# Will this change to a Trainium2 kernel pass its check?

The kernel runs 3 model parts in a row (whispe, codegen350, persimmon) on the 8 cores of one Trainium2 chip. It is written with Tile and Bass and kept as a source tree under src/, which a build step joins into one file. The check builds it, runs it in the instruction-level simulator with the race detector on, and compares the outputs with a reference. The source before the change passes.

## The change

~~~diff
--- a/src/common/consts.py
+++ b/src/common/consts.py
@@ -4,21 +4,21 @@
 EARLY = 4
 SEMS = ("c_pool", "c_early", "c_load", "c_vec", "c_vec2", "c_sel")
 IDENT, FILLED, SHAPED = 2, 12, 19
-def _vector(k, name, parts, cols, first, sem):
+def _vector(k, queue, name, parts, cols, first, sem):
     src = k.ins[name].rearrange("(h p k) -> p h k", h=parts, p=128)
     dst = k.t["vb"][:, first:first + parts * cols].rearrange("p (h k) -> p h k", h=parts)
-    k.sp.dma_start(dst, src).then_inc(k.s[sem], 16)
-def _row(k, dst, name, sem):
-    k.sp.dma_start(k.t[dst][:], k.ins[name].rearrange("(o n) -> o n", o=1)).then_inc(k.s[sem], 16)
-def sp_early(k):
+    queue.dma_start(dst, src).then_inc(k.s[sem], 16)
+def _row(k, queue, dst, name, sem):
+    queue.dma_start(k.t[dst][:], k.ins[name].rearrange("(o n) -> o n", o=1)).then_inc(k.s[sem], 16)
+def act_early(k):
     for v in VECTORS[:EARLY]:
-        _vector(k, *v, "c_early")
-    _row(k, "bv", "whispe_b_v", "c_early")
+        _vector(k, k.act, *v, "c_early")
+    _row(k, k.act, "bv", "whispe_b_v", "c_early")
 def sp_late(k):
     for v in VECTORS[EARLY:]:
-        _vector(k, *v, "c_load")
+        _vector(k, k.sp, *v, "c_load")
     for dst, name in (("bo", "whispe_b_o"), ("bd1", "whispe_b_down"), ("bd2", "codegen350_b_down"), ("bd3", "persimmon_b_down")):
-        _row(k, dst, name, "c_load")
+        _row(k, k.sp, dst, name, "c_load")
     for name in ("cos", "sin"):
         k.sp.dma_start(k.t[name][:], k.ins["codegen350_" + name].rearrange("(p m) d -> p m d", p=128)).then_inc(k.s["c_load"], 16)
 LOADED = 16 * (len(VECTORS) - EARLY + 6)
--- a/src/common/exchange.py
+++ b/src/common/exchange.py
@@ -1,4 +1,7 @@
 ALL_LANDED = 16
+def hello(k):
+    k.pool.wait_ge(k.s["c_pool"], 4)
+    gather(k, "hello", k.t["hello"][:], k.t["ones"][:, 0:16])
 def gather(k, name, dst, src, local="sent"):
     k.pool.remote_dma_broadcast_einops(dst, src, remote_sem=k.s["r_" + name], local_sem=k.s[local], repeat="R p f -> S p R f")
 def deal(k, name, dst, src):
--- a/src/common/plan.py
+++ b/src/common/plan.py
@@ -14,6 +14,7 @@
     "vb": Place(_C + 2208, (128, 104), BF),
     "vf": Place(_C + 2432, (128, 104), F32),
     "bv": Place(_C + 2880, (1, 128), BF),
+    "hello": Place(_C + 3456, (128, 8, 16), BF),
     "cos": Place(_C + 3136, (128, 4, 16), BF),
     "sin": Place(_C + 3264, (128, 4, 16), BF),
     "bo": Place(_C + 4 * KB, (1, 1024), BF),
--- a/src/common/stream.py
+++ b/src/common/stream.py
@@ -16,11 +16,11 @@
                 at += out[name].bytes
         assert at <= WEIGHTS + SLOT * (n % SLOTS + 1), n
     return out
-def issue(k, loads, n):
-    load = loads[n]
+def issue(k, loads, n, queue=None):
+    load, queue = loads[n], queue or k.sp
     for name, value in load.credit:
-        k.sp.wait_ge(k.s[name], value)
+        queue.wait_ge(k.s[name], value)
     for name, to, source, pattern, sizes, cut, _ in load.parts:
         view = k.ins[source].rearrange(pattern, **sizes)
-        k.sp.dma_start(k.t[name][to], view[cut]).then_inc(k.s[f"w{n % SLOTS}"], 16)
+        queue.dma_start(k.t[name][to], view[cut]).then_inc(k.s[f"w{n % SLOTS}"], 16)
 
--- a/src/schedule/common.py
+++ b/src/schedule/common.py
@@ -17,7 +17,7 @@
 from src.whispe import qkv as q1
 LOCAL = RING + PARTS + ("sent", "end1", "end2", "end3") + consts.SEMS + ownnorm.SEMS + mlp.SEMS
 LOCAL += n1.SEMS + fold.SEMS + q1.SEMS + a1.SEMS + o1.SEMS + f1.SEMS + tb.SEMS + q2.SEMS + a2.SEMS + f2.SEMS + u3.SEMS + f3.SEMS
-REMOTE = o1.REMOTE + m1.REMOTE + f1.REMOTE + q2.REMOTE + m2.REMOTE + f2.REMOTE + u3.REMOTE + d3.REMOTE + f3.REMOTE
+REMOTE = ("r_hello",) + o1.REMOTE + m1.REMOTE + f1.REMOTE + q2.REMOTE + m2.REMOTE + f2.REMOTE + u3.REMOTE + d3.REMOTE + f3.REMOTE
 HAND2 = ownnorm.Own(2, (0, 64), (6, 7), (2, 3), "y0", "own2", "ln")
 def end(k, name):
     for engine in (k.pe, k.act, k.dve, k.pool):
--- a/src/schedule/ends.py
+++ b/src/schedule/ends.py
@@ -17,7 +17,8 @@
     done |= {(k.s["w8"], 16): [t["wu30"][:]], (k.s["w9"], 16): [t["wu31"][:]], (k.s["w0"], 64): [t["wu32"][:]], (k.s["w1"], 32): [t["wu33"][:]]}
     done |= {(k.s["w2"], 32): [t["wd30"][:]], (k.s["w3"], 32): [t["wd31"][:]], (k.s["w4"], 32): [t["wd32"][:]], (k.s["w5"], 64): [t["wo2"][:]]}
     done |= _parts(k, {0: 32, 1: 32, 2: 32, 3: 32})
-    done |= {(k.s["sent"], 16 * 9): [t["y0"][:], t["own2"][:]]}
+    done |= {(k.s["sent"], 16 * 10): [t["y0"][:], t["own2"][:]]}
+    done |= {(k.s["r_hello"], 16): [t["hello"][:]]}
     done |= {(k.s["r_y00"], 16): [k.d["y00"][:, :]], (k.s["r_y01"], 16): [k.d["y01"][:, :]]}
     return done
 def second(k):
--- a/src/schedule/first.py
+++ b/src/schedule/first.py
@@ -3,7 +3,7 @@
 from src.codegen350 import mlp as m2
 from src.codegen350 import qkv as q2
 from src.codegen350 import tables as tb
-from src.common import consts, mlp, stream, warm
+from src.common import consts, exchange, mlp, stream, warm
 from src.common import ownnorm as own
 from src.common import softmax as sm
 from src.schedule.common import HAND2, end
@@ -15,22 +15,18 @@
 from src.whispe import outproj as o1
 from src.whispe import qkv as q1
 def sp(k, loads):
-    for m in (0, 1, 2):
+    for m in range(6):
         n1.sp_tokens(k, m)
-    stream.issue(k, loads, 0)
-    n1.sp_tokens(k, 3)
-    consts.sp_early(k)
-    for m in (4, 5):
-        n1.sp_tokens(k, m)
-    o1.sp_own_rows(k)
     for n in (1, 2, 3, 4):
         stream.issue(k, loads, n)
+    o1.sp_own_rows(k)
     consts.sp_late(k)
     for n in range(5, 15):
         stream.issue(k, loads, n)
 def pool(k):
     consts.pool_ident(k)
     consts.pool_fill(k)
+    exchange.hello(k)
     for m in range(6):
         n1.pool_rstd(k, m)
     consts.pool_shape(k)
@@ -61,26 +57,28 @@
     n1.dve_moments(k, 1)
     n1.dve_scale(k, 0)
     n1.dve_moments(k, 2)
+    n1.dve_moments(k, 3)
+    n1.lift(k, 1)
     consts.dve_early(k)
     fold.dve(k)
-    n1.dve_scale(k, 2)
-    for m in (3, 4):
-        n1.dve_moments(k, m)
-    n1.dve_scale(k, 4)
+    n1.dve_moments(k, 4)
+    n1.lift(k, 3)
     n1.dve_moments(k, 5)
     consts.dve_sel(k)
-    for g in (0, 1):
-        q1.dve_values(k, g)
+    n1.dve_scale(k, 5)
+    q1.dve_values(k, 0)
+    n1.lift(k, 5)
+    q1.dve_values(k, 1)
     a1.dve(k)
     u0, u1 = o1.NORM
     own.dve_stats(k, u0)
     own.dve_moments(k, u0)
     own.dve_scale(k, u0)
+    own.dve_lift(k, u0)
+    o1.dve_low(k, 0)
     own.dve_stats(k, u1)
     own.dve_moments(k, u1)
-    own.dve_lift(k, u0)
     own.dve_scale(k, u1)
-    o1.dve_low(k, 0)
     own.dve_lift(k, u1)
     o1.dve_low(k, 1)
     tb.dve_tables(k)
@@ -103,25 +101,25 @@
     a2.dve(k)
     for q in (6, 7):
         mlp.dve_part(k, q, m2.PIECES[q][1][1])
-def act(k):
+def act(k, loads):
+    stream.issue(k, loads, 0, k.act)
+    consts.act_early(k)
     n1.act_scale(k, 1)
-    n1.act_lift(k, 0)
-    n1.act_lift(k, 1)
+    n1.lift(k, 0)
+    n1.act_scale(k, 2)
+    n1.lift(k, 2)
     fold.act(k)
-    n1.act_lift(k, 2)
     n1.act_scale(k, 3)
-    n1.act_lift(k, 3)
+    n1.act_scale(k, 4)
     q1.act_evacuate(k, 0)
-    n1.act_scale(k, 5)
-    n1.act_lift(k, 4)
-    n1.act_lift(k, 5)
+    n1.lift(k, 4)
     q1.act_evacuate(k, 1)
     a1.act(k)
     u0, u1 = o1.NORM
     own.act_keep(k, u0)
     own.act_scale(k, u0)
+    own.act_lift(k, u0)
     own.act_keep(k, u1)
-    own.act_lift(k, u0)
     own.act_scale(k, u1)
     own.act_lift(k, u1)
     tb.act_turned(k)
@@ -159,8 +157,10 @@
     n1.pe_turn(k, 3)
     q1.pe(k, 0)
     n1.pe_turn(k, 4)
+    q1.pe_values(k, 0)
     n1.pe_turn(k, 5)
     q1.pe(k, 1)
+    q1.pe_values(k, 1)
     warm.pe(k, 6, 0)
     a1.pe(k)
     o1.pe(k, 0)
@@ -235,7 +235,7 @@
 def emit(k, loads):
     sp(k, loads)
     pool(k)
-    act(k)
+    act(k, loads)
     dve(k)
     pe(k)
     end(k, "end1")
--- a/src/whispe/config.py
+++ b/src/whispe/config.py
@@ -1,5 +1,8 @@
 T, BLOCKS = 768, 3
 TILES = 6
+GROUPS = ((0, 4), (4, 6))
+ON_DVE = (0, 5)
+LIFT_DVE = (1, 3, 5)
 OWN = (64, 32)
 ROWS = ((0, 64), (64, 96))
 _ALL = slice(None)
--- a/src/whispe/norm_in.py
+++ b/src/whispe/norm_in.py
@@ -1,5 +1,8 @@
 from src.common.types import ACT, ALU, BF, EPS
-SEMS = tuple(f"x{m}" for m in range(6)) + ("n1_st", "n1_ag", "n1_ve", "n1_pw", "n1_nb", "n1_even", "n1_odd", "n1_tp", "n1_ev")
+from src.whispe.config import LIFT_DVE, ON_DVE
+SEMS = tuple(f"x{m}" for m in range(6)) + ("n1_st", "n1_ag", "n1_ve", "n1_pw", "n1_nb", "n1_sd", "n1_sa", "n1_tp", "n1_la", "n1_ld")
+ACT_TILES = tuple(m for m in range(6) if m not in ON_DVE)
+LIFT_ACT = tuple(m for m in range(6) if m not in LIFT_DVE)
 def sp_tokens(k, m):
     x = k.ins["whispe_x"].rearrange("(m p) d -> m p d", p=128)
     k.sp.dma_start(k.t[f"x{m}"][:], x[m]).then_inc(k.s[f"x{m}"], 16)
@@ -18,7 +21,7 @@
         k.pool.wait_ge(k.s["c_pool"], 3)
     k.pool.wait_ge(k.s["n1_ve"], m + 1)
     k.pool.tensor_tensor(rs[:, m:m + 1], ve[:, m:m + 1], k.t["half"][:, 0:1], ALU.pow).then_inc(k.s["n1_pw"], 1)
-    if m % 2:
+    if m not in ON_DVE:
         k.pool.wait_ge(k.s["n1_pw"], m + 1)
         k.pool.tensor_scalar(nb[:, m:m + 1], mv[:, m, 0:1], rs[:, m:m + 1], -1.0, ALU.mult, ALU.mult).then_inc(k.s["n1_nb"], 1)
 def dve_scale(k, m):
@@ -26,25 +29,36 @@
     if m >= 3:
         k.dve.wait_ge(k.s["n1_tp"], m - 2)
     mean, rs = k.t["n1_mv"][:, m, 0:1], k.t["n1_rs"][:, m:m + 1]
-    k.dve.tensor_scalar(k.t[f"n{m % 3}"][:], k.t[f"x{m}"][:], mean, rs, ALU.subtract, ALU.mult).then_inc(k.s["n1_even"], 1)
+    k.dve.tensor_scalar(k.t[f"n{m % 3}"][:], k.t[f"x{m}"][:], mean, rs, ALU.subtract, ALU.mult).then_inc(k.s["n1_sd"], 1)
 def act_scale(k, m):
-    k.act.wait_ge(k.s["n1_nb"], m // 2 + 1)
+    k.act.wait_ge(k.s["n1_nb"], ACT_TILES.index(m) + 1)
     if m >= 3:
         k.act.wait_ge(k.s["n1_tp"], m - 2)
     nb, rs = k.t["n1_nb"][:, m:m + 1], k.t["n1_rs"][:, m:m + 1]
-    k.act.activation(k.t[f"n{m % 3}"][:], k.t[f"x{m}"][:], ACT.Identity, bias=nb, scale=rs).then_inc(k.s["n1_odd"], 1)
+    k.act.activation(k.t[f"n{m % 3}"][:], k.t[f"x{m}"][:], ACT.Identity, bias=nb, scale=rs).then_inc(k.s["n1_sa"], 1)
+def lifted(engine, k, m):
+    if m in LIFT_DVE:
+        engine.wait_ge(k.s["n1_ld"], LIFT_DVE.index(m) + 1)
+    else:
+        engine.wait_ge(k.s["n1_la"], LIFT_ACT.index(m) + 1)
 def pe_turn(k, m):
-    k.pe.wait_ge(k.s["n1_odd" if m % 2 else "n1_even"], m // 2 + 1)
-    if m == 0:
-        k.pe.wait_ge(k.s["c_pool"], 2)
+    if m in ON_DVE:
+        k.pe.wait_ge(k.s["n1_sd"], ON_DVE.index(m) + 1)
+    else:
+        k.pe.wait_ge(k.s["n1_sa"], ACT_TILES.index(m) + 1)
     if m >= 2:
-        k.pe.wait_ge(k.s["n1_ev"], m - 1)
+        lifted(k.pe, k, m - 2)
     out, n = k.bank[m % 2][:].bitcast(BF), k.t[f"n{m % 3}"]
     for c in range(8):
         turn = k.pe.transpose(out[:, 128 * c:128 * c + 128], n[:, c::8], k.t["ident"][:])
     turn.then_inc(k.s["n1_tp"], 1)
-def act_lift(k, m):
-    k.act.wait_ge(k.s["n1_tp"], m + 1)
+def lift(k, m):
     src = k.bank[m % 2][:].bitcast(BF).rearrange("p (c t) -> p c t", c=8)
-    k.act.copy(k.t["hT"][:, :, 128 * m:128 * m + 128], src).then_inc(k.s["n1_ev"], 1)
+    out = k.t["hT"][:, :, 128 * m:128 * m + 128]
+    if m in LIFT_DVE:
+        k.dve.wait_ge(k.s["n1_tp"], m + 1)
+        k.dve.tensor_copy(out, src).then_inc(k.s["n1_ld"], 1)
+    else:
+        k.act.wait_ge(k.s["n1_tp"], m + 1)
+        k.act.copy(out, src).then_inc(k.s["n1_la"], 1)
 
--- a/src/whispe/qkv.py
+++ b/src/whispe/qkv.py
@@ -1,4 +1,5 @@
 from src.common.types import ACT
+from src.whispe.config import GROUPS
 SEMS = ("q1_mm", "q1_ev", "q1_vv", "q1_pad")
 def dve_pads(k):
     for h in (0, 1):
@@ -7,33 +8,37 @@
         k.dve.memset(k.t[f"k1{h}"][pad], 1.0).then_inc(k.s["q1_pad"], 1)
     k.dve.memset(k.t["v1"][:, :, :, 64:65], 1.0).then_inc(k.s["q1_pad"], 1)
 def pe(k, g):
-    hT, w = k.t["hT"], k.t["wf1"]
-    bq, bk, bv = (k.bank[2 + 3 * g + i] for i in range(3))
-    cols = slice(384 * g, 384 * g + 384)
-    k.pe.wait_ge(k.s["n1_ev"], 3 * g + 3)
-    for i, bank in enumerate((bq, bk)):
+    a, b = GROUPS[g]
+    k.pe.wait_ge(k.s["n1_la"], (2, 3)[g])
+    k.pe.wait_ge(k.s["n1_ld"], (2, 3)[g])
+    for i in (0, 1):
         for c in range(8):
             if g == 0 and i == 0:
                 k.pe.wait_ge(k.s["q1_wf"], c + 1)
-            mm = k.pe.matmul(bank[:, 0:384], w[:, i, c], hT[:, c, cols], start=c == 0, stop=c == 7)
+            out = k.bank[2 + 3 * g + i][:, 0:128 * (b - a)]
+            mm = k.pe.matmul(out, k.t["wf1"][:, i, c], k.t["hT"][:, c, 128 * a:128 * b], start=c == 0, stop=c == 7)
         mm.then_inc(k.s["q1_mm"], 1)
+def pe_values(k, g):
+    a, b = GROUPS[g]
     if g == 0:
         k.pe.wait_ge(k.s["q1_fb"], 3)
-    for u in range(3):
-        out, t0 = bv[:, 128 * u:128 * u + 128], 384 * g + 128 * u
+    for m in range(a, b):
+        out = k.bank[4 + 3 * g][:, 128 * (m - a):128 * (m - a) + 128]
         k.pe.matmul(out, k.t["ones"][0:1, :], k.t["vb1"][:], start=True, stop=False)
         for c in range(8):
-            mm = k.pe.matmul(out, hT[:, c, t0:t0 + 128], w[:, 2, c], start=False, stop=c == 7)
+            mm = k.pe.matmul(out, k.t["hT"][:, c, 128 * m:128 * m + 128], k.t["wf1"][:, 2, c], start=False, stop=c == 7)
     mm.then_inc(k.s["q1_mm"], 1)
 def act_evacuate(k, g):
+    a, b = GROUPS[g]
     for i, n in enumerate("qk"):
         k.act.wait_ge(k.s["q1_mm"], 3 * g + i + 1)
         bank = k.bank[2 + 3 * g + i]
         for h in (0, 1):
             r = slice(64 * h, 64 * h + 64)
-            k.act.activation(k.t[f"{n}1{h}"][r, 384 * g:384 * g + 384], bank[r, 0:384], ACT.Identity, bias=k.t["qb1"][r, i:i + 1]).then_inc(k.s["q1_ev"], 1)
+            k.act.activation(k.t[f"{n}1{h}"][r, 128 * a:128 * b], bank[r, 0:128 * (b - a)], ACT.Identity, bias=k.t["qb1"][r, i:i + 1]).then_inc(k.s["q1_ev"], 1)
 def dve_values(k, g):
+    a, b = GROUPS[g]
     k.dve.wait_ge(k.s["q1_mm"], 3 * g + 3)
-    src = k.bank[4 + 3 * g][:, 0:384].rearrange("p (t h e) -> p t h e", t=3, h=2)
-    k.dve.tensor_copy(k.t["v1"][:, 3 * g:3 * g + 3, :, 0:64], src).then_inc(k.s["q1_vv"], 1)
+    src = k.bank[4 + 3 * g][:, 0:128 * (b - a)].rearrange("p (t h e) -> p t h e", t=b - a, h=2)
+    k.dve.tensor_copy(k.t["v1"][:, a:b, :, 0:64], src).then_inc(k.s["q1_vv"], 1)
 
~~~

## Review

The change moves early loads to the Activation queue, adds a hello broadcast, and regroups norm and projection work. Question: which bytes lie around _C + 3456 in src/common/plan.py, where the change places hello?

~~~text
$ cat -n src/common/plan.py | sed -n '1,35p'
1	from src.common.arena import CONST, END, RING, Place
2	from src.common.types import BF, F32, KB
3	_C = CONST
4	PLACES = {
5	    "ident": Place(_C, (128, 128), BF),
6	    "ones": Place(_C + 256, (128, 128), BF),
7	    "sel": Place(_C + 512, (128, 176), BF),
8	    "seltmp": Place(_C + 896, (128, 16, 8), BF),
9	    "half": Place(_C + 1152, (128, 8), F32),
10	    "mask": Place(_C + 1184, (128, 128), BF),
11	    "maskT": Place(_C + 1440, (128, 128), BF),
12	    "swap": Place(_C + 1696, (128, 64, 2), BF),
13	    "spread": Place(_C + 1952, (128, 2, 2, 16, 2), BF),
14	    "vb": Place(_C + 2208, (128, 104), BF),
15	    "vf": Place(_C + 2432, (128, 104), F32),
16	    "bv": Place(_C + 2880, (1, 128), BF),
17	    "cos": Place(_C + 3136, (128, 4, 16), BF),
18	    "sin": Place(_C + 3264, (128, 4, 16), BF),
19	    "bo": Place(_C + 4 * KB, (1, 1024), BF),
20	    "bd1": Place(END - 4 * KB, (1, 1024), BF),
21	    "bd2": Place(END - 2 * KB, (1, 1024), BF),
22	    "bd3": Place(_C + 6 * KB, (1, 2048), BF),
23	    "cosT": Place(_C + 10 * KB, (32, 512), BF),
24	    "sinT": Place(_C + 11 * KB, (32, 512), BF),
25	    "ctab": Place(_C + 12 * KB, (128, 512), BF),
26	    "stab": Place(_C + 13 * KB, (128, 512), BF),
27	    "y0": Place(RING + 8 * KB, (96, 1024), BF),
28	} | {f"part{i}": Place(RING + 2 * KB * i, (128, 1024), BF) for i in range(4)}
29	VECTORS = (
30	    ("whispe_g_a", 1, 8, 0), ("whispe_b_a", 1, 8, 8), ("whispe_b_q", 1, 1, 16), ("whispe_b_k", 1, 1, 17),
31	    ("whispe_g_m", 1, 8, 18), ("whispe_b_m", 1, 8, 26), ("whispe_b_up", 1, 4, 34),
32	    ("codegen350_g_a", 1, 8, 38), ("codegen350_b_a", 1, 8, 46), ("codegen350_b_up", 1, 4, 54),
33	    ("persimmon_g_m", 2, 8, 58), ("persimmon_b_m", 2, 8, 74), ("persimmon_b_up", 1, 8, 90),
34	)
35	COL = {name: first for name, _, _, first in VECTORS}
~~~

Tile hello ends at offset 3712 (3456 plus 8 times 16 times 2), above sin ending at 3392 and below bo at 4096, within this plan. Question here: what is the order of the sp, pool and first DVE calls in src/schedule/first.py before the change?

~~~text
$ cat -n src/schedule/first.py | sed -n '1,80p'
1	from src.codegen350 import attention as a2
2	from src.codegen350 import finish as f2
3	from src.codegen350 import mlp as m2
4	from src.codegen350 import qkv as q2
5	from src.codegen350 import tables as tb
6	from src.common import consts, mlp, stream, warm
7	from src.common import ownnorm as own
8	from src.common import softmax as sm
9	from src.schedule.common import HAND2, end
10	from src.whispe import attention as a1
11	from src.whispe import finish as f1
12	from src.whispe import fold
13	from src.whispe import mlp as m1
14	from src.whispe import norm_in as n1
15	from src.whispe import outproj as o1
16	from src.whispe import qkv as q1
17	def sp(k, loads):
18	    for m in (0, 1, 2):
19	        n1.sp_tokens(k, m)
20	    stream.issue(k, loads, 0)
21	    n1.sp_tokens(k, 3)
22	    consts.sp_early(k)
23	    for m in (4, 5):
24	        n1.sp_tokens(k, m)
25	    o1.sp_own_rows(k)
26	    for n in (1, 2, 3, 4):
27	        stream.issue(k, loads, n)
28	    consts.sp_late(k)
29	    for n in range(5, 15):
30	        stream.issue(k, loads, n)
31	def pool(k):
32	    consts.pool_ident(k)
33	    consts.pool_fill(k)
34	    for m in range(6):
35	        n1.pool_rstd(k, m)
36	    consts.pool_shape(k)
37	    consts.pool_late(k)
38	    for g in (0, 1):
39	        o1.pool_deal(k, g)
40	    for g in (0, 1):
41	        own.pool_rstd(k, o1.NORM[g])
42	        if g:
43	            k.pool.wait_ge(k.s["r_e20b"], 16)
44	            own.pool_gather(k, o1.NORM[1], "e21", "hall11")
45	        else:
46	            own.pool_gather_halves(k, o1.NORM[0], "e20", "hall10")
47	    for q in range(4):
48	        mlp.pool_part(k, q, f"e3{q}", f"land1{q}")
49	    own.pool_rstd(k, HAND2)
50	    own.pool_gather_halves(k, HAND2, "e4", "hall2")
51	    k.pool.wait_ge(k.s["r_e4b"], 16)
52	    for q in (4, 5):
53	        mlp.pool_part(k, q, f"e3{q}", f"land1{q}")
54	    for g in (0, 1):
55	        f1.pool_collect(k, g)
56	    for q in (6, 7):
57	        mlp.pool_part(k, q, f"e5{m2.PIECES[q][0]}", f"land2{m2.PIECES[q][0]}")
58	def dve(k):
59	    q1.dve_pads(k)
60	    n1.dve_moments(k, 0)
61	    n1.dve_moments(k, 1)
62	    n1.dve_scale(k, 0)
63	    n1.dve_moments(k, 2)
64	    consts.dve_early(k)
65	    fold.dve(k)
66	    n1.dve_scale(k, 2)
67	    for m in (3, 4):
68	        n1.dve_moments(k, m)
69	    n1.dve_scale(k, 4)
70	    n1.dve_moments(k, 5)
71	    consts.dve_sel(k)
72	    for g in (0, 1):
73	        q1.dve_values(k, g)
74	    a1.dve(k)
75	    u0, u1 = o1.NORM
76	    own.dve_stats(k, u0)
77	    own.dve_moments(k, u0)
78	    own.dve_scale(k, u0)
79	    own.dve_stats(k, u1)
80	    own.dve_moments(k, u1)
~~~

Open hazards: ident wait removed, early loads moved, own lift order, q1 counts, hello semaphores and its landing. Next question: which pool increments make c_pool 2, 3 and 4?

~~~text
$ cat -n src/common/consts.py | sed -n '1,56p'
1	from src.common.plan import VECTORS
2	from src.common.types import ALU, AX
3	NEG = -(2.0 ** 100)
4	EARLY = 4
5	SEMS = ("c_pool", "c_early", "c_load", "c_vec", "c_vec2", "c_sel")
6	IDENT, FILLED, SHAPED = 2, 12, 19
7	def _vector(k, name, parts, cols, first, sem):
8	    src = k.ins[name].rearrange("(h p k) -> p h k", h=parts, p=128)
9	    dst = k.t["vb"][:, first:first + parts * cols].rearrange("p (h k) -> p h k", h=parts)
10	    k.sp.dma_start(dst, src).then_inc(k.s[sem], 16)
11	def _row(k, dst, name, sem):
12	    k.sp.dma_start(k.t[dst][:], k.ins[name].rearrange("(o n) -> o n", o=1)).then_inc(k.s[sem], 16)
13	def sp_early(k):
14	    for v in VECTORS[:EARLY]:
15	        _vector(k, *v, "c_early")
16	    _row(k, "bv", "whispe_b_v", "c_early")
17	def sp_late(k):
18	    for v in VECTORS[EARLY:]:
19	        _vector(k, *v, "c_load")
20	    for dst, name in (("bo", "whispe_b_o"), ("bd1", "whispe_b_down"), ("bd2", "codegen350_b_down"), ("bd3", "persimmon_b_down")):
21	        _row(k, dst, name, "c_load")
22	    for name in ("cos", "sin"):
23	        k.sp.dma_start(k.t[name][:], k.ins["codegen350_" + name].rearrange("(p m) d -> p m d", p=128)).then_inc(k.s["c_load"], 16)
24	LOADED = 16 * (len(VECTORS) - EARLY + 6)
25	def pool_ident(k):
26	    s = k.s["c_pool"]
27	    k.pool.memset(k.t["ident"][:], 1.0).then_inc(s, 1)
28	    k.pool.wait_ge(s, 1)
29	    k.pool.affine_select(k.t["ident"][:], k.t["ident"][:], [[-1, 128]], ALU.is_equal, 0.0, base=0, channel_multiplier=1).then_inc(s, 1)
30	def pool_fill(k):
31	    t, s = k.t, k.s["c_pool"]
32	    for name, value in (("half", -0.5), ("ones", 1.0), ("sel", 0.0), ("seltmp", 1.0), ("mask", 0.0), ("maskT", 0.0), ("spread", 1.0)):
33	        k.pool.memset(t[name][:], value).then_inc(s, 1)
34	    k.pool.memset(t["swap"][:, :, 0], -1.0).then_inc(s, 1)
35	    k.pool.memset(t["swap"][:, :, 1], 1.0).then_inc(s, 1)
36	    k.pool.memset(t["cosT"][:], 1.0).then_inc(s, 1)
37	def pool_shape(k):
38	    t, s = k.t, k.s["c_pool"]
39	    k.pool.wait_ge(s, FILLED)
40	    k.pool.affine_select(t["seltmp"][:], t["seltmp"][:], [[1, 16], [16, 8]], ALU.is_equal, 0.0, base=0, channel_multiplier=-1).then_inc(s, 1)
41	    for name, sign in (("mask", 1), ("maskT", -1)):
42	        k.pool.affine_select(t[name][:], t[name][:], [[-sign, 128]], ALU.is_ge, NEG, base=0, channel_multiplier=sign).then_inc(s, 1)
43	    for e in (0, 1):
44	        k.pool.affine_select(t["swap"][:, :, e], t["swap"][:, :, e], [[-2, 64]], ALU.is_equal, 0.0, base=e - 1, channel_multiplier=1).then_inc(s, 1)
45	    k.pool.affine_select(t["spread"][:, :, 0], t["spread"][:, :, 0], [[0, 2], [-1, 16], [0, 2]], ALU.is_equal, 0.0, base=0, channel_multiplier=1).then_inc(s, 1)
46	    k.pool.affine_select(t["spread"][:, :, 1], t["spread"][:, :, 1], [[0, 2], [0, 16], [0, 2]], ALU.is_equal, 0.0, base=-16, channel_multiplier=1).then_inc(s, 1)
47	def dve_early(k):
48	    k.dve.wait_ge(k.s["c_early"], 16 * (EARLY + 1))
49	    k.dve.tensor_copy(k.t["vf"][:, 0:18], k.t["vb"][:, 0:18]).then_inc(k.s["c_vec"], 1)
50	def pool_late(k):
51	    k.pool.wait_ge(k.s["c_load"], LOADED)
52	    k.pool.tensor_copy(k.t["vf"][:, 18:98], k.t["vb"][:, 18:98]).then_inc(k.s["c_vec2"], 1)
53	def dve_sel(k):
54	    k.dve.wait_ge(k.s["c_pool"], FILLED + 1)
55	    with k.nc.allow_low_precision("sums of one 1 and zeros"):
56	        k.dve.tensor_reduce(k.t["sel"][:, 80:96], k.t["seltmp"][:], AX.X, ALU.add).then_inc(k.s["c_sel"], 1)
~~~

Ident is done at c_pool 2, and ones is the 4th increment. Question here: what stands on the DVE, Activation and PE lists from line 80 of src/schedule/first.py on?

~~~text
$ cat -n src/schedule/first.py | sed -n '80,159p'
80	    own.dve_moments(k, u1)
81	    own.dve_lift(k, u0)
82	    own.dve_scale(k, u1)
83	    o1.dve_low(k, 0)
84	    own.dve_lift(k, u1)
85	    o1.dve_low(k, 1)
86	    tb.dve_tables(k)
87	    for g in (0, 1):
88	        mlp.dve_gain(k, m1.FFN[g])
89	    for q in range(4):
90	        mlp.dve_part(k, q, m1.BANKS[q][1])
91	    q2.dve_pads(k)
92	    own.dve_stats(k, HAND2)
93	    own.dve_moments(k, HAND2)
94	    own.dve_scale(k, HAND2)
95	    own.dve_lift(k, HAND2)
96	    for q in (4, 5):
97	        mlp.dve_part(k, q, m1.BANKS[q][1])
98	    mlp.dve_gain(k, m2.FFN)
99	    for n in (0, 1):
100	        q2.dve_products(k, n)
101	    q2.dve_values(k)
102	    f1.dve_rows(k)
103	    a2.dve(k)
104	    for q in (6, 7):
105	        mlp.dve_part(k, q, m2.PIECES[q][1][1])
106	def act(k):
107	    n1.act_scale(k, 1)
108	    n1.act_lift(k, 0)
109	    n1.act_lift(k, 1)
110	    fold.act(k)
111	    n1.act_lift(k, 2)
112	    n1.act_scale(k, 3)
113	    n1.act_lift(k, 3)
114	    q1.act_evacuate(k, 0)
115	    n1.act_scale(k, 5)
116	    n1.act_lift(k, 4)
117	    n1.act_lift(k, 5)
118	    q1.act_evacuate(k, 1)
119	    a1.act(k)
120	    u0, u1 = o1.NORM
121	    own.act_keep(k, u0)
122	    own.act_scale(k, u0)
123	    own.act_keep(k, u1)
124	    own.act_lift(k, u0)
125	    own.act_scale(k, u1)
126	    own.act_lift(k, u1)
127	    tb.act_turned(k)
128	    for tile in range(4):
129	        mlp.act_gelu(k, m1.FFN[0], tile)
130	    for q in range(4):
131	        mlp.act_part(k, q, m1.BANKS[q][0])
132	    for tile in range(4):
133	        mlp.act_gelu(k, m1.FFN[1], tile)
134	    own.act_keep(k, HAND2)
135	    own.act_scale(k, HAND2)
136	    own.act_lift(k, HAND2)
137	    for q in (4, 5):
138	        mlp.act_part(k, q, m1.BANKS[q][0])
139	    for n in (0, 1):
140	        q2.act_turned(k, n)
141	    q2.act_values(k)
142	    f1.act_rows(k)
143	    a2.act(k)
144	    for tile in range(4):
145	        mlp.act_gelu(k, m2.FFN, tile)
146	        sm.act_lift(k, a2.C, tile)
147	    for q in (6, 7):
148	        mlp.act_part(k, q, m2.PIECES[q][1][0])
149	def pe(k):
150	    k.pe.wait_ge(k.s["c_pool"], 12)
151	    warm.pe(k, 8, 2)
152	    n1.pe_turn(k, 0)
153	    warm.pe(k, 3, 2)
154	    n1.pe_turn(k, 1)
155	    warm.pe(k, 3, 2)
156	    fold.pe(k)
157	    n1.pe_turn(k, 2)
158	    warm.pe(k, 3, 2)
159	    n1.pe_turn(k, 3)
~~~

PE waits for c_pool 12 first (src/schedule/first.py 150), past ident's 2. The PE list begins within lines 80 to 159 of the same file. Question here: what follows from line 159 on?

~~~text
$ cat -n src/schedule/first.py | sed -n '159,238p'
159	    n1.pe_turn(k, 3)
160	    q1.pe(k, 0)
161	    n1.pe_turn(k, 4)
162	    n1.pe_turn(k, 5)
163	    q1.pe(k, 1)
164	    warm.pe(k, 6, 0)
165	    a1.pe(k)
166	    o1.pe(k, 0)
167	    o1.pe_open(k, 1)
168	    o1.pe_half(k, 1, 0)
169	    own.pe_turn(k, o1.NORM[0])
170	    o1.pe_half(k, 1, 1)
171	    k.pe.wait_ge(k.s["a1_mn"], 6)
172	    k.pe.wait_ge(k.s["a1_lf"], 6)
173	    own.pe_turn(k, o1.NORM[1])
174	    tb.pe_turn(k)
175	    warm.pe(k, 4, 3)
176	    tb.pe_spread(k)
177	    big, small = m1.FFN
178	    k.pe.wait_ge(k.s["ln_lo"], 4)
179	    k.pe.wait_ge(k.s["ln_ea"], 2)
180	    k.pe.wait_ge(k.s["ln_eb"], 2)
181	    k.pe.wait_ge(k.s["w3"], 16)
182	    for half in (0, 1):
183	        for tile in range(4):
184	            mlp.pe_up(k, big, tile, half)
185	    k.pe.wait_ge(k.s["w4"], 16)
186	    k.pe.wait_ge(k.s["ge"], 4)
187	    k.pe.wait_ge(k.s["tb_out"], 2)
188	    for q in range(4):
189	        if q >= 2:
190	            k.pe.wait_ge(k.s["da"], q - 1)
191	            k.pe.wait_ge(k.s["db"], q - 1)
192	        mlp.pe_down(k, big, q, m1.BANKS[q])
193	    for tile in range(4):
194	        mlp.pe_up(k, small, tile)
195	    f1.pe_residual(k, 0)
196	    f1.pe_sum(k, 0)
197	    k.pe.wait_ge(k.s["da"], 4)
198	    k.pe.wait_ge(k.s["db"], 4)
199	    k.pe.wait_ge(k.s["ge"], 8)
200	    mlp.pe_down(k, small, 0, m1.BANKS[4])
201	    own.pe_turn(k, HAND2)
202	    k.pe.wait_ge(k.s["da"], 5)
203	    k.pe.wait_ge(k.s["db"], 5)
204	    mlp.pe_down(k, small, 1, m1.BANKS[5])
205	    warm.pe(k, 10, 4)
206	    k.pe.wait_ge(k.s["da"], 6)
207	    k.pe.wait_ge(k.s["db"], 6)
208	    k.pe.wait_ge(k.s["w5"], 64)
209	    for half in (0, 1):
210	        q2.pe(k, half)
211	    k.pe.wait_ge(k.s["w6"], 16)
212	    mlp.pe_up(k, m2.FFN, 0)
213	    for n in (0, 1):
214	        q2.pe_rotate(k, n)
215	    q2.pe_values(k)
216	    k.pe.wait_ge(k.s["ln_na"], 3)
217	    k.pe.wait_ge(k.s["ln_nc"], 3)
218	    f1.pe_residual(k, 1)
219	    f1.pe_sum(k, 1)
220	    mlp.pe_up(k, m2.FFN, 1)
221	    a2.pe_first_scores(k)
222	    k.pe.wait_ge(k.s["y0_a"], 1)
223	    k.pe.wait_ge(k.s["y0_b"], 1)
224	    mlp.pe_up(k, m2.FFN, 2)
225	    a2.pe_block(k, 0)
226	    mlp.pe_up(k, m2.FFN, 3)
227	    a2.pe_block(k, 1)
228	    for n in range(4):
229	        a2.pe_mix(k, n)
230	    k.pe.wait_ge(k.s["w7"], 16)
231	    k.pe.wait_ge(k.s["ge"], 12)
232	    k.pe.wait_ge(k.s["a2_lf"], 4)
233	    for q in (6, 7):
234	        m2.pe_down(k, q)
235	def emit(k, loads):
236	    sp(k, loads)
237	    pool(k)
238	    act(k)
~~~

The change makes the DVE lift of the first own norm and the low part earlier, and the Activation lift too. Question here: which waits and banks do these functions in src/common/ownnorm.py use?

~~~text
$ cat -n src/common/ownnorm.py | sed -n '1,76p'
1	from typing import NamedTuple
2	from src.common.exchange import gather
3	from src.common.types import ACT, ALU, BF, EPS
4	SEMS = ("ln_x", "ln_st", "ln_ag", "ln_ve", "ln_pw", "ln_hi", "ln_nb", "ln_na", "ln_nc", "ln_tp", "ln_ea", "ln_eb", "ln_lo")
5	class Own(NamedTuple):
6	    u: int
7	    rows: tuple
8	    x: tuple
9	    turned: tuple
10	    keep: str
11	    own: str
12	    scratch: str
13	    @property
14	    def r(self):
15	        return slice(*self.rows)
16	def dve_stats(k, o):
17	    st = k.t[o.scratch + "_st"]
18	    k.dve.wait_ge(k.s["ln_x"], 2 * o.u + 1)
19	    k.dve.bn_stats(st[o.r, 0:6], k.bank[o.x[0]][o.r, :])
20	    k.dve.wait_ge(k.s["ln_x"], 2 * o.u + 2)
21	    k.dve.bn_stats(st[o.r, 6:12], k.bank[o.x[1]][o.r, :]).then_inc(k.s["ln_st"], 1)
22	def dve_moments(k, o):
23	    mv, ve = k.t[o.scratch + "_mv"], k.t[o.scratch + "_ve"]
24	    k.dve.wait_ge(k.s["ln_st"], o.u + 1)
25	    k.dve.bn_aggr(mv[o.r], k.t[o.scratch + "_st"][o.r]).then_inc(k.s["ln_ag"], 1)
26	    k.dve.wait_ge(k.s["ln_ag"], o.u + 1)
27	    k.dve.tensor_scalar_add(ve[o.r, 0:1], mv[o.r, 1:2], EPS).then_inc(k.s["ln_ve"], 1)
28	def pool_rstd(k, o):
29	    k.pool.wait_ge(k.s["ln_ve"], o.u + 1)
30	    rs, ve = k.t[o.scratch + "_rs"], k.t[o.scratch + "_ve"]
31	    k.pool.tensor_tensor(rs[o.r, 0:1], ve[o.r, 0:1], k.t["half"][o.r, 0:1], ALU.pow).then_inc(k.s["ln_pw"], 1)
32	def act_keep(k, o):
33	    k.act.wait_ge(k.s["ln_st"], o.u + 1)
34	    for i in (0, 1):
35	        k.act.copy(k.t[o.keep][o.r, 512 * i:512 * i + 512], k.bank[o.x[i]][o.r, :]).then_inc(k.s["ln_hi"], 1)
36	def dve_scale(k, o):
37	    mv, rs, nb = (k.t[o.scratch + x] for x in ("_mv", "_rs", "_nb"))
38	    k.dve.wait_ge(k.s["ln_pw"], o.u + 1)
39	    k.dve.tensor_scalar(nb[o.r, 0:1], mv[o.r, 0:1], rs[o.r, 0:1], -1.0, ALU.mult, ALU.mult).then_inc(k.s["ln_nb"], 1)
40	    k.dve.wait_ge(k.s["ln_hi"], 2 * o.u + 1)
41	    k.dve.tensor_scalar(k.t[o.scratch + "_n"][o.r, 0:512], k.bank[o.x[0]][o.r, :], mv[o.r, 0:1], rs[o.r, 0:1], ALU.subtract, ALU.mult).then_inc(k.s["ln_na"], 1)
42	def act_scale(k, o):
43	    if o.u:
44	        k.act.wait_ge(k.s["ln_tp"], 2 * o.u)
45	    k.act.wait_ge(k.s["ln_nb"], o.u + 1)
46	    rs, nb = k.t[o.scratch + "_rs"], k.t[o.scratch + "_nb"]
47	    k.act.activation(k.t[o.scratch + "_n"][o.r, 512:1024], k.bank[o.x[1]][o.r, :], ACT.Identity, bias=nb[o.r, 0:1], scale=rs[o.r, 0:1]).then_inc(k.s["ln_nc"], 1)
48	def pe_turn(k, o):
49	    k.pe.wait_ge(k.s["ln_na"], o.u + 1)
50	    k.pe.wait_ge(k.s["ln_nc"], o.u + 1)
51	    n, ng = k.t[o.scratch + "_n"], o.rows[1] - o.rows[0]
52	    for c in range(8):
53	        out = k.bank[o.turned[c // 4]][:].bitcast(BF)[:, ng * (c % 4):ng * (c % 4) + ng]
54	        tp = k.pe.transpose(out, n[o.r, c::8], k.t["ident"][o.r, o.r])
55	        if c % 4 == 3:
56	            tp.then_inc(k.s["ln_tp"], 1)
57	def act_lift(k, o):
58	    ng = o.rows[1] - o.rows[0]
59	    k.act.wait_ge(k.s["ln_tp"], 2 * o.u + 1)
60	    src = k.bank[o.turned[0]][:].bitcast(BF)[:, 0:4 * ng].rearrange("p (c t) -> p c t", c=4)
61	    k.act.copy(k.t[o.own][:, 0:4], src).then_inc(k.s["ln_ea"], 1)
62	def dve_lift(k, o):
63	    ng = o.rows[1] - o.rows[0]
64	    k.dve.wait_ge(k.s["ln_tp"], 2 * o.u + 2)
65	    src = k.bank[o.turned[1]][:].bitcast(BF)[:, 0:4 * ng].rearrange("p (c t) -> p c t", c=4)
66	    k.dve.tensor_copy(k.t[o.own][:, 4:8], src).then_inc(k.s["ln_eb"], 1)
67	def pool_gather(k, o, name, hall):
68	    k.pool.wait_ge(k.s["ln_ea"], o.u + 1)
69	    k.pool.wait_ge(k.s["ln_eb"], o.u + 1)
70	    gather(k, name, k.t[hall][:].rearrange("p r c t -> p r (c t)"), k.t[o.own][:].rearrange("p c t -> p (c t)"))
71	def pool_gather_halves(k, o, name, hall):
72	    n = 4 * (o.rows[1] - o.rows[0])
73	    dst, src = k.t[hall][:].rearrange("p r c t -> p r (c t)"), k.t[o.own][:].rearrange("p c t -> p (c t)")
74	    for half, lifted in enumerate(("ln_ea", "ln_eb")):
75	        k.pool.wait_ge(k.s[lifted], o.u + 1)
76	        gather(k, name + "ab"[half], dst[:, :, n * half:n * half + n], src[:, n * half:n * half + n])
~~~

src/common/ownnorm.py 57 to 66 gave the lift waits. Question here: which semaphores does src/whispe/outproj.py wait for and raise in own rows, the low part and the projection?

~~~text
$ cat -n src/whispe/outproj.py | sed -n '1,47p'
1	from concourse import bass
2	from src.common.exchange import deal
3	from src.common.ownnorm import Own
4	from src.common.types import ALU
5	from src.whispe.config import OWN, ROWS
6	SEMS = ("xo",)
7	REMOTE = ("r_e10", "r_e11")
8	NORM = tuple(Own(g, ROWS[g], (4 * g, 4 * g + 1), (4 * g + 2, 4 * g + 3), "x1h", f"own1{g}", "ln") for g in (0, 1))
9	def sp_own_rows(k):
10	    pid = k.sp.partition_id()
11	    for j in range(3):
12	        k.sp.dma_start(k.t["xo"][32 * j:32 * j + 32], k.ins["whispe_x"][bass.ds(pid * 32 + 256 * j, 32), :]).then_inc(k.s["xo"], 16)
13	def pool_deal(k, g):
14	    k.pool.wait_ge(k.s["a1_lf"], 6 if g else 4)
15	    deal(k, f"e1{g}", k.t[f"mixR1{g}"][:], k.t[f"mixT1{g}"][:])
16	def pe_open(k, g):
17	    r = slice(*ROWS[g])
18	    if g == 0:
19	        k.pe.wait_ge(k.s["xo"], 48)
20	        k.pe.wait_ge(k.s["c_load"], 16 * 15)
21	        k.pe.wait_ge(k.s["a1_mx"], 24)
22	    else:
23	        k.pe.wait_ge(k.s["a1_ex"], 18)
24	    for i in (0, 1):
25	        out, cols = k.bank[4 * g + i][r, :], slice(512 * i, 512 * i + 512)
26	        k.pe.matmul(out, k.t["ones"][0:1, 0:OWN[g]], k.t["bo"][:, cols], start=True, stop=False)
27	        k.pe.matmul(out, k.t["ident"][0:r.stop, r], k.t["xo"][0:r.stop, cols], start=False, stop=False)
28	def pe_half(k, g, i):
29	    r, cols = slice(*ROWS[g]), slice(512 * i, 512 * i + 512)
30	    if g == 0 and i == 0:
31	        k.pe.wait_ge(k.s["w1"], 16)
32	        k.pe.wait_ge(k.s["w2"], 16)
33	    if i == 0:
34	        k.pe.wait_ge(k.s[f"r_e1{g}"], 16)
35	    for c in range(8):
36	        mm = k.pe.matmul(k.bank[4 * g + i][r, :], k.t[f"mixR1{g}"][:, c], k.t[f"wo1{c // 4}"][:, c % 4, cols], start=False, stop=c == 7)
37	    mm.then_inc(k.s["ln_x"], 1)
38	def pe(k, g):
39	    pe_open(k, g)
40	    pe_half(k, g, 0)
41	    pe_half(k, g, 1)
42	def dve_low(k, g):
43	    r = slice(*ROWS[g])
44	    k.dve.wait_ge(k.s["ln_nc"], g + 1)
45	    for i in (0, 1):
46	        cols = slice(512 * i, 512 * i + 512)
47	        k.dve.tensor_tensor(k.t["x1l"][r, cols], k.bank[4 * g + i][r, :], k.t["x1h"][r, cols], ALU.subtract).then_inc(k.s["ln_lo"], 1)
~~~

The new Activation list puts lift 2 ahead of fold.act, while PE runs fold.pe ahead of turn 2. Question: does fold.pe wait for anything that fold.act raises?

~~~text
$ cat -n src/whispe/fold.py | sed -n '1,29p'
1	from src.common.plan import COL
2	from src.common.types import ACT, ALU
3	SEMS = ("q1_wf", "q1_fs", "q1_fb")
4	def dve(k):
5	    g = COL["whispe_g_a"]
6	    k.dve.wait_ge(k.s["w0"], 48)
7	    k.dve.wait_ge(k.s["c_vec"], 1)
8	    for c in range(8):
9	        k.dve.tensor_scalar_mul(k.t["wf1"][:, :, c], k.t["wqkv1"][:, :, c], k.t["vf"][:, g + c:g + c + 1]).then_inc(k.s["q1_wf"], 1)
10	def pe(k):
11	    w, b, bank = k.t["wqkv1"], COL["whispe_b_a"], k.bank[7]
12	    k.pe.wait_ge(k.s["w0"], 48)
13	    k.pe.wait_ge(k.s["c_early"], 16 * 5)
14	    for i in (0, 1):
15	        for c in range(8):
16	            k.pe.matmul(bank[:, i:i + 1], w[:, i, c], k.t["vb"][:, b + c:b + c + 1], start=c == 0, stop=c == 7)
17	    k.pe.wait_ge(k.s["c_pool"], 12)
18	    k.pe.matmul(bank[0:1, 128:256], k.t["ones"][0:1, 0:1], k.t["bv"][:], start=True, stop=False)
19	    for c in range(8):
20	        mm = k.pe.matmul(bank[0:1, 128:256], k.t["vb"][:, b + c:b + c + 1], w[:, 2, c], start=False, stop=c == 7)
21	    mm.then_inc(k.s["q1_fs"], 1)
22	def act(k):
23	    vf, bank = k.t["vf"], k.bank[7]
24	    k.act.wait_ge(k.s["q1_fs"], 1)
25	    k.act.wait_ge(k.s["c_vec"], 1)
26	    for i, n in enumerate("qk"):
27	        b = COL["whispe_b_" + n]
28	        k.act.activation(k.t["qb1"][:, i:i + 1], bank[:, i:i + 1], ACT.Identity, bias=vf[:, b:b + 1]).then_inc(k.s["q1_fb"], 1)
29	    k.act.copy(k.t["vb1"][:], bank[0:1, 128:256]).then_inc(k.s["q1_fb"], 1)
~~~

fold.pe waits for w0, c_early and c_pool (src/whispe/fold.py 12, 13, 17), and fold.act raises only q1_fb in its lines, so that cycle does not close. The change adds one more use of the local semaphore sent and one remote semaphore. Question here: which lines of src use gather or remote DMA, or name the renamed norm semaphores?

~~~text
$ grep -rnE '"sent"|'"'"'sent'"'"'|gather\(|deal\(|remote|REMOTE|n1_(ev|even|odd)|act_lift\(k, m|sp_early|LOCAL' src
src/main.py:33:        sems.take(k, names.LOCAL, names.REMOTE)
src/bringup/base.py:62:def gather(k, mine, every, pattern, **kw):
src/bringup/base.py:66:        inc = cc.remote_dma_broadcast_einops(every, mine, remote_sem=s, **pattern, **kw)
src/bringup/l2.py:46:    gather(k, own[:].rearrange("p k t -> p (k t)"), hA[:], dict(repeat="R p f -> S p R f"))
src/bringup/l2.py:103:        gather(k, part[:], land[:, m, :], dict(rearrange="R (S i) d -> S (R i) d"))
src/bringup/l2.py:113:    gather(k, y1[:], land1[:], dict(repeat="R p f -> S p R f"))
src/bringup/l1.py:47:    gather(k, mixT[:], mixR[:], dict(rearrange="R p S t -> S p R t"))
src/bringup/l1.py:69:    gather(k, own[:].rearrange("p k t -> p (k t)"), hA[:], dict(repeat="R p f -> S p R f"))
src/bringup/l1.py:87:        gather(k, part[:], land[:, m, :], dict(rearrange="R (S i) d -> S (R i) d"))
src/bringup/l1.py:96:    gather(k, y0[:], land0[:], dict(repeat="R p f -> S p R f"))
src/bringup/l3.py:19:    gather(k, own[:].rearrange("p k t -> p (k t)"), nA[:], dict(repeat="R p f -> S p R f"))
src/bringup/l3.py:49:        gather(k, part[:], land[:, m, :], dict(rearrange="R (S i) d -> S (R i) d"))
src/bringup/l3.py:60:    gather(k, y2[:], land2[:], dict(repeat="R p f -> S p R f"))
src/common/consts.py:13:def sp_early(k):
src/common/exchange.py:2:def gather(k, name, dst, src, local="sent"):
src/common/exchange.py:3:    k.pool.remote_dma_broadcast_einops(dst, src, remote_sem=k.s["r_" + name], local_sem=k.s[local], repeat="R p f -> S p R f")
src/common/exchange.py:4:def deal(k, name, dst, src):
src/common/exchange.py:5:    k.pool.remote_dma_broadcast_einops(dst, src, remote_sem=k.s["r_" + name], local_sem=k.s["sent"], rearrange="R p S t -> S p R t")
src/common/exchange.py:7:    k.pool.remote_dma_broadcast_einops(dst, src, remote_sem=k.s["r_" + name], local_sem=k.s[local], rearrange="R (S i) d -> S (R i) d")
src/common/exchange.py:9:    k.pool.remote_dma_broadcast_einops(dst, src, remote_sem=k.s["r_" + name], local_sem=k.s["sent"], repeat="R t d -> S (R t) d")
src/common/sems.py:3:def take(k, local, remote):
src/common/sems.py:7:    for name in remote:
src/common/ownnorm.py:67:def pool_gather(k, o, name, hall):
src/common/ownnorm.py:70:    gather(k, name, k.t[hall][:].rearrange("p r c t -> p r (c t)"), k.t[o.own][:].rearrange("p c t -> p (c t)"))
src/common/ownnorm.py:76:        gather(k, name + "ab"[half], dst[:, :, n * half:n * half + n], src[:, n * half:n * half + n])
src/whispe/norm_in.py:2:SEMS = tuple(f"x{m}" for m in range(6)) + ("n1_st", "n1_ag", "n1_ve", "n1_pw", "n1_nb", "n1_even", "n1_odd", "n1_tp", "n1_ev")
src/whispe/norm_in.py:29:    k.dve.tensor_scalar(k.t[f"n{m % 3}"][:], k.t[f"x{m}"][:], mean, rs, ALU.subtract, ALU.mult).then_inc(k.s["n1_even"], 1)
src/whispe/norm_in.py:35:    k.act.activation(k.t[f"n{m % 3}"][:], k.t[f"x{m}"][:], ACT.Identity, bias=nb, scale=rs).then_inc(k.s["n1_odd"], 1)
src/whispe/norm_in.py:37:    k.pe.wait_ge(k.s["n1_odd" if m % 2 else "n1_even"], m // 2 + 1)
src/whispe/norm_in.py:41:        k.pe.wait_ge(k.s["n1_ev"], m - 1)
src/whispe/norm_in.py:46:def act_lift(k, m):
src/whispe/norm_in.py:49:    k.act.copy(k.t["hT"][:, :, 128 * m:128 * m + 128], src).then_inc(k.s["n1_ev"], 1)
src/whispe/mlp.py:3:REMOTE = ("r_e20a", "r_e20b", "r_e21") + tuple(f"r_e3{q}" for q in range(6))
src/whispe/outproj.py:7:REMOTE = ("r_e10", "r_e11")
src/whispe/outproj.py:13:def pool_deal(k, g):
src/whispe/outproj.py:15:    deal(k, f"e1{g}", k.t[f"mixR1{g}"][:], k.t[f"mixT1{g}"][:])
src/whispe/finish.py:4:REMOTE = ("r_y00", "r_y01")
src/whispe/qkv.py:13:    k.pe.wait_ge(k.s["n1_ev"], 3 * g + 3)
src/persimmon/down.py:3:REMOTE = tuple(f"r_e7{x}" for x in range(4))
src/persimmon/up.py:5:REMOTE = ("r_e6a", "r_e6b")
(57 lines in all)
~~~

Line 33 of src/main.py was found to call sems.take with LOCAL and REMOTE. Question here: how does src/common/sems.py take a remote semaphore?

~~~text
$ cat -n src/common/sems.py | sed -n '1,9p'
1	RING = tuple(f"w{i}" for i in range(10))
2	PARTS = tuple(f"p{i}" for i in range(4))
3	def take(k, local, remote):
4	    for name in local:
5	        assert name not in k.s, name
6	        k.s[name] = k.tc.alloc_semaphore(name)
7	    for name in remote:
8	        assert name not in k.s, name
9	        k.s[name] = k.tc.alloc_semaphore(name, fresh=True)
~~~

Remote names use fresh=True. The attention reads q, k and v tiles that the change now fills in groups of 4 and 2 tiles. Question here: which counts of q1_ev and q1_vv does src/whispe/attention.py wait for?

~~~text
$ cat -n src/whispe/attention.py | sed -n '1,46p'
1	from src.common import softmax as sm
2	from src.whispe.config import Attn as C
3	SEMS = sm.sems(C)
4	def pe(k):
5	    k.pe.wait_ge(k.s["q1_ev"], 8)
6	    k.pe.wait_ge(k.s["q1_vv"], 2)
7	    k.pe.wait_ge(k.s["q1_pad"], 5)
8	    sm.pe_scores(k, C, 0)
9	    sm.pe_scores(k, C, 1)
10	    for b in (0, 1, 2):
11	        sm.pe_rows(k, C, b)
12	        if b < 2:
13	            sm.pe_scores(k, C, 2 * b + 2)
14	        for a in range(6):
15	            sm.pe_logits(k, C, b, a)
16	            if b and a == 1:
17	                sm.pe_mix(k, C, 2 * b - 2)
18	            if b < 2 and a == 2:
19	                sm.pe_scores(k, C, 2 * b + 3)
20	            if b and a == 3:
21	                sm.pe_turn(k, C, 2 * b - 2)
22	                sm.pe_mix(k, C, 2 * b - 1)
23	        if b:
24	            sm.pe_turn(k, C, 2 * b - 1)
25	    for n in (4, 5):
26	        sm.pe_mix(k, C, n)
27	        sm.pe_turn(k, C, n)
28	def dve(k):
29	    for n in (0, 1, 2, 3):
30	        sm.dve_max(k, C, n)
31	    for n in (0, 1):
32	        sm.dve_max(k, C, n + 4)
33	        sm.dve_norm(k, C, n)
34	    for n in (2, 3, 4, 5):
35	        sm.dve_norm(k, C, n)
36	def act(k):
37	    for b in (0, 1, 2):
38	        sm.act_rows(k, C, b)
39	        for a in range(6):
40	            sm.act_exp(k, C, b, a)
41	            if b and a == 3:
42	                sm.act_lift(k, C, 2 * b - 2)
43	        if b:
44	            sm.act_lift(k, C, 2 * b - 1)
45	    for n in (4, 5):
46	        sm.act_lift(k, C, n)
~~~

Attention waits for q1_ev 8 and q1_vv 2, so group sizes reach no partial count. The weight ring shares w0 between load 0, now on the Activation queue, and a later load of slot 0. Question: which lines of src hold any credit naming a norm or fold semaphore?

~~~text
$ grep -rnE 'barrier|handshake|n1_tp|q1_wf|q1_mm|q1_fs|q1_fb|n1_pw|n1_nb|"wqkv1"|"wu32"|"wk2|k\.act\.dma|queue|LOADS = \(|\("ge"|"sent"' src
src/common/exchange.py:2:def gather(k, name, dst, src, local="sent"):
src/common/exchange.py:5:    k.pool.remote_dma_broadcast_einops(dst, src, remote_sem=k.s["r_" + name], local_sem=k.s["sent"], rearrange="R p S t -> S p R t")
src/common/exchange.py:9:    k.pool.remote_dma_broadcast_einops(dst, src, remote_sem=k.s["r_" + name], local_sem=k.s["sent"], repeat="R t d -> S (R t) d")
src/whispe/config.py:6:_QKV = tuple(("wqkv1", (_ALL, i), f"whispe_w_{n}", "(p k) n -> p k n", dict(p=128), (), (128, 3, 8, 128)) for i, n in enumerate("qkv"))
src/whispe/config.py:8:LOADS = (
src/whispe/norm_in.py:2:SEMS = tuple(f"x{m}" for m in range(6)) + ("n1_st", "n1_ag", "n1_ve", "n1_pw", "n1_nb", "n1_even", "n1_odd", "n1_tp", "n1_ev")
src/whispe/norm_in.py:20:    k.pool.tensor_tensor(rs[:, m:m + 1], ve[:, m:m + 1], k.t["half"][:, 0:1], ALU.pow).then_inc(k.s["n1_pw"], 1)
src/whispe/norm_in.py:22:        k.pool.wait_ge(k.s["n1_pw"], m + 1)
src/whispe/norm_in.py:23:        k.pool.tensor_scalar(nb[:, m:m + 1], mv[:, m, 0:1], rs[:, m:m + 1], -1.0, ALU.mult, ALU.mult).then_inc(k.s["n1_nb"], 1)
src/whispe/norm_in.py:25:    k.dve.wait_ge(k.s["n1_pw"], m + 1)
src/whispe/norm_in.py:27:        k.dve.wait_ge(k.s["n1_tp"], m - 2)
src/whispe/norm_in.py:31:    k.act.wait_ge(k.s["n1_nb"], m // 2 + 1)
src/whispe/norm_in.py:33:        k.act.wait_ge(k.s["n1_tp"], m - 2)
src/whispe/norm_in.py:34:    nb, rs = k.t["n1_nb"][:, m:m + 1], k.t["n1_rs"][:, m:m + 1]
src/whispe/norm_in.py:45:    turn.then_inc(k.s["n1_tp"], 1)
src/whispe/norm_in.py:47:    k.act.wait_ge(k.s["n1_tp"], m + 1)
src/whispe/plan.py:19:        "n1_nb": Place(_a + 51 * KB + 576, (128, 8), F32, "start", "norm1"),
src/whispe/fold.py:3:SEMS = ("q1_wf", "q1_fs", "q1_fb")
src/whispe/fold.py:9:        k.dve.tensor_scalar_mul(k.t["wf1"][:, :, c], k.t["wqkv1"][:, :, c], k.t["vf"][:, g + c:g + c + 1]).then_inc(k.s["q1_wf"], 1)
src/whispe/fold.py:11:    w, b, bank = k.t["wqkv1"], COL["whispe_b_a"], k.bank[7]
src/whispe/fold.py:21:    mm.then_inc(k.s["q1_fs"], 1)
src/whispe/fold.py:24:    k.act.wait_ge(k.s["q1_fs"], 1)
src/whispe/fold.py:28:        k.act.activation(k.t["qb1"][:, i:i + 1], bank[:, i:i + 1], ACT.Identity, bias=vf[:, b:b + 1]).then_inc(k.s["q1_fb"], 1)
src/whispe/fold.py:29:    k.act.copy(k.t["vb1"][:], bank[0:1, 128:256]).then_inc(k.s["q1_fb"], 1)
src/whispe/qkv.py:2:SEMS = ("q1_mm", "q1_ev", "q1_vv", "q1_pad")
src/whispe/qkv.py:17:                k.pe.wait_ge(k.s["q1_wf"], c + 1)
src/whispe/qkv.py:19:        mm.then_inc(k.s["q1_mm"], 1)
src/whispe/qkv.py:21:        k.pe.wait_ge(k.s["q1_fb"], 3)
src/whispe/qkv.py:27:    mm.then_inc(k.s["q1_mm"], 1)
src/whispe/qkv.py:30:        k.act.wait_ge(k.s["q1_mm"], 3 * g + i + 1)
src/whispe/qkv.py:36:    k.dve.wait_ge(k.s["q1_mm"], 3 * g + 3)
src/persimmon/config.py:4:LOADS = (
src/persimmon/config.py:7:    (_UP[2:3], "attn1", "mlp3", (("q1_wf", 8), ("q1_fb", 3), ("mg", 8))),
src/persimmon/finish.py:29:    queue = k.act if n == 3 else k.sp
src/persimmon/finish.py:30:    queue.dma_start(out[n], k.t[f"got2{n // 2}"][32 * (n % 2):32 * (n % 2) + 32])
src/schedule/common.py:18:LOCAL = RING + PARTS + ("sent", "end1", "end2", "end3") + consts.SEMS + ownnorm.SEMS + mlp.SEMS
src/schedule/ends.py:17:    done |= {(k.s["w8"], 16): [t["wu30"][:]], (k.s["w9"], 16): [t["wu31"][:]], (k.s["w0"], 64): [t["wu32"][:]], (k.s["w1"], 32): [t["wu33"][:]]}
src/schedule/ends.py:20:    done |= {(k.s["sent"], 16 * 9): [t["y0"][:], t["own2"][:]]}
src/schedule/ends.py:28:    done |= {(k.s["sent"], 16 * 4): [t["y10"][:], t["y11"][:]]}
src/schedule/ends.py:35:    done |= {(k.s["sent"], 16 * 2): [t["y20"][:], t["y21"][:]]}
(42 lines in all)
~~~

The later load of slot 0 holds the credit q1_wf 8 and q1_fb 3 (src/persimmon/config.py 7), so w0 stays ordered. A minimum size for the hello broadcast stays open, as do name joining, the id count and the entry handshake. Question: does the run of the changed kernel agree with a pass?

## Verdict

1. Norm: scales and lifts are redistributed, with n1_sd/n1_sa and n1_la/n1_ld counts. Scales 3, 4 and 5 wait for n1_tp 1, 2 and 3 before reusing n0, n1 and n2; turns 2 to 5 wait for the lift two tiles earlier. Ident keeps c_pool 12 (first.py 150).
2. Order: lift 2 now precedes fold.act, but fold.pe (fold.py 12, 13, 17) waits for no result of fold.act, so turn 2 is reached. Group 0 waits for n1_la 2 and n1_ld 2, tiles 0 to 3; scale 3 follows fold.act and feeds turn 3, ordering qb1.
3. Projection: 4 times 128 float32 columns fill one 512-column bank. q1_mm keeps the order q, k, v; values 0 waits for q1_fb 3 before bank 7 is reused. Attention waits for q1_ev 8 and q1_vv 2.
4. Ring: the later load of slot 0 has credit q1_wf 8 and q1_fb 3 (persimmon/config.py 7), after both w0 readers.
5. Own norm: low 0 waits for ln_nc 1, after both copies of the first keep; lift 0 waits for ln_tp 2, before pe_half(1, 1).
6. Hello: bytes 3456 to 3712 are free; ones is the fourth c_pool increment; r_hello is fresh and listed; sent rises by one send.
7. Weighs most, open: size limits, ids and entry handshake of the early broadcast, and name joining. It likely behaves as the existing gathers.

Forecast: passes.

## The check

~~~text
tile_stack_whispe_codegen350_persimmon.py: 39 modules, 1624 lines
Relative error of output 0 in the simulator: 3.503e-03
Relative error of output 1 in the simulator: 4.930e-03
Relative error of output 2 in the simulator: 5.715e-03
1 passed
~~~

## What the pass rests on

The run agreed with the forecast: it passed, with relative errors 3.503e-03, 4.930e-03 and 5.715e-03, so none of the four open points of the hello broadcast or the joining stopped the check. The change splits the lifts between two engines. Question: does removing the n1_ld wait before the q and k products make the check fail, and by which message?

In src/whispe/qkv.py, pe(k, g) waits for n1_ld 2 and 3 before matmuls read the hT columns lifted on DVE, tiles 1, 3 and 5. Turn 3 waits for n1_ld 1 and turn 5 for n1_ld 2, but turn 5 stands behind the group 0 products, and nothing on PE then waits for n1_ld 3. The waits for q1_wf do not cover lift 3, since fold.dve precedes it on DVE. Without the wait, PE reads hT of tile 3 unordered with the DVE copy, likely a data race or a read of unwritten bytes.

~~~diff
--- a/src/whispe/qkv.py
+++ b/src/whispe/qkv.py
@@ -10,7 +10,6 @@
 def pe(k, g):
     a, b = GROUPS[g]
     k.pe.wait_ge(k.s["n1_la"], (2, 3)[g])
-    k.pe.wait_ge(k.s["n1_ld"], (2, 3)[g])
     for i in (0, 1):
         for c in range(8):
             if g == 0 and i == 0:
~~~

The check should fail on hT between the DVE lift of tile 3 and the PE matmuls of group 0, likely with a RaceCondition, or first with an uninitialized read of hT.

~~~text
tile_stack_whispe_codegen350_persimmon.py: 39 modules, 1623 lines
E   concourse.bass_interp.WorkerFailure: Worker process crashed during simulation: 1 (exit code 1), 2 (exit code 1), 3 (exit code 1), 4 (exit code 1), 5 (exit code 1), 6 (exit code 1), 7 (exit code 1), 8 (exit code 1)
E   Worker 1 raised RuntimeError: Attempt to read data for sbuf tensor timed_kernel/hT_150 (id: 63) accessed memory that's partially uninitialized [len(self.mem_ids) = 152]
E   caused by RuntimeError: in instruction I-1020: OpDebugInfo(OpDebugInfoData { op_name: None, tensorizer_id: None, filename: Some("tile_stack_whispe_codegen350_persimmon.py"), lineno: Some(1096), bass_funcname: Some("whispe_qkv__pe"), kernel_name: Some("test_tile_stack_whispe_codegen350_persimmon:timed_kernel"), 
E   (The other workers' errors are in this exception's `raised`, and on stderr.)
1 failed
~~~

## Why

The change splits the lifts into hT between Activation, counted by n1_la, and DVE, counted by n1_ld. In src/whispe/qkv.py, pe waits for both counts: 2 and 2 before group 0 (tiles 0 to 3), 3 and 3 before group 1. That version passed. With the n1_ld wait removed for both groups, worker 1 stopped in whispe_qkv__pe on a partially uninitialized read of hT; this came from the check of reads, not the race detector. The runs do not isolate which group or tile was unwritten, nor do they test the hello broadcast, the moved loads or the reordered own norm separately.

In these runs, the check passed where PE waited, before the q and k products, for counts covering every hT tile of their group (n1_ev before, n1_la with n1_ld after), and failed without the n1_ld wait.

Read before the verdict: src/common/plan.py:1-35, src/schedule/first.py:1-80, src/common/consts.py:1-56, src/schedule/first.py:80-159, src/schedule/first.py:159-238, src/common/ownnorm.py:1-76, src/whispe/outproj.py:1-47, src/whispe/fold.py:1-29, src/common/sems.py:1-9, src/whispe/attention.py:1-46.
